# Will this change to a Trainium2 kernel pass its check?

The kernel runs 3 model parts in a row (unet, mamba780, pythia1b) on the 8 cores of one Trainium2 chip. It is written with Tile and Bass and kept as a source tree under src/, which a build step joins into one file. The check builds it, runs it in the instruction-level simulator with the race detector on, and compares the outputs with a reference. The source before the change passes.

## The change

~~~diff
--- a/src/common/consts.py
+++ b/src/common/consts.py
@@ -44,5 +44,7 @@
     v.tensor_reduce(m["sel4"], m["identf"].rearrange("p (g k) -> p k g", g=4), AX.X, ALU.add).then_inc(s.dve)
     v.wait_ge(s.dve, n.dve + 10)
     v.tensor_copy(m["sel4b"], m["sel4"]).then_inc(s.dve)
-    return n._replace(dve=n.dve + 11, pool=n.pool + 11)
+    v.wait_ge(s.pool, n.pool + 10)
+    v.tensor_copy(m["trib"], m["tri"]).then_inc(s.dve)
+    return n._replace(dve=n.dve + 12, pool=n.pool + 11)
 
--- a/src/common/kit.py
+++ b/src/common/kit.py
@@ -17,9 +17,9 @@
         self.pe, self.act, self.dve, self.pool = (tc.alloc_semaphore(f"{n}_at") for n in ("pe", "act", "dve", "pool"))
         self.par = [tc.alloc_semaphore(f"par{i}") for i in range(5)]
         self.ring = [tc.alloc_semaphore(f"ring{i}") for i in range(RING)]
-        self.sent, self.gone = (tc.alloc_semaphore(n) for n in ("sent", "gone"))
+        self.sent, self.gone, self.settled = (tc.alloc_semaphore(n) for n in ("sent", "gone", "settled"))
         self.recv = [tc.alloc_semaphore(f"recv{i}", fresh=True) for i in range(LANES)]
-        self.credit = [tc.alloc_semaphore(f"credit{i}", fresh=True) for i in range(3)]
+        self.credit = [tc.alloc_semaphore(f"credit{i}", fresh=True) for i in range(4)]
 def whole(tensor):
     return tensor[tuple(slice(None) for _ in tensor.shape)]
 class Kit:
--- a/src/mamba/block.py
+++ b/src/mamba/block.py
@@ -1,22 +1,23 @@
 from src.common import exchange
 from src.mamba import handover, out, prenorm, proj, ssd
-def run(kit, n):
-    m, s, g = kit.m, kit.s, kit.nc.gpsimd
+def project(kit, n):
     xg_at = n.dve + 2
     n = prenorm.run(kit, n)
-    n = proj.run(kit, n, xg_at)
+    return proj.run(kit, n, xg_at)
+def scan(kit, n):
+    m, s, g = kit.m, kit.s, kit.nc.gpsimd
     n = ssd.states(kit, n)
     n = ssd.chunk(kit, n, 0, n.pool)
     n = ssd.values(kit, n, 0)
+    first = n.pool
     n = handover.block(kit, n, 2, (1, 2))
-    n = ssd.chunk(kit, n, 1, n.pool - 2)
+    n = ssd.chunk(kit, n, 1, first)
+    n = out.run(kit, n, 2, 7)
     n = ssd.values(kit, n, 1)
-    for b, banks in ((0, (6, 7)), (1, (3, 4)), (3, (6, 7))):
-        n = handover.block(kit, n, b, banks)
-    g.wait_ge(s.pe, n.pe)
-    exchange.grant(kit, 2, [m["Z2"], m["Z0"], m["Z1"]])
-    n = out.run(kit, n, 2, 0)
-    n = ssd.chunk(kit, n, 2, n.pool - 3)
-    n = out.run(kit, n, 0, 1)
-    return out.run(kit, n, 1, 2)
+    for b in (0, 1, 3):
+        n = handover.block(kit, n, b, (1, 2))
+    g.wait_ge(s.act, n.act)
+    exchange.grant(kit, 3, [m["Z0"], m["Z1"]])
+    exchange.grant(kit, 0, [m["GP"]])
+    return n
 
--- a/src/mamba/config.py
+++ b/src/mamba/config.py
@@ -11,5 +11,5 @@
 }
 GA, GO, TV, TP = 0, 12, 15, 27
 ORDER = (2, 0, 1)
-PG, Z, DT, U, WO, END = 33, 39, 45, 51, 57, 58
+PG, Z, DT, U, WO, END = 34, 40, 46, 52, 58, 59
 
--- a/src/mamba/handover.py
+++ b/src/mamba/handover.py
@@ -2,6 +2,7 @@
 from src.mamba.config import COLS
 def block(kit, n, b, banks):
     nc, m, s = kit.nc, kit.m, kit.s
+    a, g = nc.scalar, nc.gpsimd
     y = m["y0n"][:, b, 0:1280].rearrange("p (r x) -> p r x", x=160)
     nc.tensor.wait_ge(s.act, n.act)
     nc.tensor.wait_ge(s.dve, n.dve)
@@ -13,21 +14,20 @@
             mm = nc.tensor.transpose(out, m["G0"][:, 5 * half + k, 128 * b : 128 * b + 128], m["identb"])
         mm.then_inc(s.pe)
     first, second = (kit.psb(i)[:, 0:640].rearrange("p (t k) -> p t k", k=128) for i in banks)
-    nc.scalar.wait_ge(s.pe, n.pe + 1)
-    nc.scalar.copy(y[:, 0:5, 0:128], first).then_inc(s.act)
-    nc.vector.wait_ge(s.pe, n.pe + 2)
-    nc.vector.tensor_copy(y[:, 5:8, 0:128], second[:, 0:3]).then_inc(s.dve)
-    for a in range(2):
-        nc.vector.tensor_copy(y[:, :, 128 + 16 * a : 144 + 16 * a], second[:, 3 + a].rearrange("p (r k) -> p r k", r=8)).then_inc(s.dve)
-    g = nc.gpsimd
-    g.wait_ge(s.act, n.act + 1)
-    g.wait_ge(s.dve, n.dve + 3)
+    a.wait_ge(s.pe, n.pe + 1)
+    a.copy(y[:, 0:5, 0:128], first).then_inc(s.act)
+    a.wait_ge(s.pe, n.pe + 2)
+    a.copy(y[:, 5:8, 0:128], second[:, 0:3]).then_inc(s.act)
+    for i in range(2):
+        a.copy(y[:, :, 128 + 16 * i : 144 + 16 * i], second[:, 3 + i].rearrange("p (r k) -> p r k", r=8)).then_inc(s.act)
+    n = n._replace(pe=n.pe + 2, act=n.act + 4)
     if b == 3:
-        return n._replace(pe=n.pe + 2, act=n.act + 1, dve=n.dve + 3)
+        return n
+    g.wait_ge(s.act, n.act)
     g.tensor_copy(m["y0n"][:, b, 1280:1536], m["y0n"][:, b, 0:256]).then_inc(s.pool)
     g.wait_ge(s.pool, n.pool + 1)
     g.tensor_copy(m["xres"][:, b], m["y0n"][:, b, bass.ds(kit.core["gpsimd"] * COLS, COLS)]).then_inc(s.pool)
-    return n._replace(pe=n.pe + 2, act=n.act + 1, dve=n.dve + 3, pool=n.pool + 2)
+    return n._replace(pool=n.pool + 2)
 def store(kit):
     out = kit.outs[0].rearrange("(b p) c -> p b c", p=128)
     kit.nc.sync.dma_start(out=out, in_=kit.m["y0n"][:, :, 0:1280])
--- a/src/mamba/out.py
+++ b/src/mamba/out.py
@@ -27,7 +27,7 @@
     v.wait_ge(s.pool, n.pool + 1)
     v.wait_ge(s.pe, n.pe + 1)
     v.scalar_tensor_tensor(m["yo"][:, b], ps, r[:, 1:2], m["xres"][:, b], ALU.mult, ALU.add).then_inc(s.dve)
-    g.wait_ge(s.credit[2], 32)
+    g.wait_ge(*((s.credit[2], 32) if b == 2 else (s.credit[3], 16)))
     g.wait_ge(s.dve, n.dve + 3)
     exchange.send(kit, ZLANE[b], m[f"Z{b}"], m["yo"][:, b])
     return n._replace(pe=n.pe + 1, dve=n.dve + 3, pool=n.pool + 1, sent=n.sent + 16)
--- a/src/mamba/plan.py
+++ b/src/mamba/plan.py
@@ -1,59 +1,62 @@
-from src.common.arena import BF16, F32, M_OUT, M_PRE, M_PROJ, M_SSD, P_LN, U_AT, U_IN, U_O
+from src.common.arena import BF16, F32, M_OUT, M_PRE, M_PROJ, M_SSD, P_AT, P_END, U_IN, U_O
 D = 168064
 S = 5120
 V = 69824
+C = 209312
 ROWS = [
     ("mz", 51200, (128, 12, 392), BF16, U_IN, M_PROJ),
     ("mu", 60608, (128, 12, 384), BF16, U_IN, M_PROJ),
     ("mpg", V, (128, 12, 256), BF16, U_IN, M_PROJ),
     ("mwo", 76928, (128, 24, 192), BF16, U_IN, M_OUT),
     ("G0", 30720, (128, 10, 512), BF16, U_O, M_SSD),
-    ("y0n", D, (128, 4, 1536), BF16, M_SSD, M_OUT),
+    ("y0n", D, (128, 4, 1536), BF16, M_SSD, P_END),
     ("xg", D + 12288, (128, 12, 384), BF16, M_PRE, M_PROJ),
     ("up", D + 21504, (128, 5, 388), BF16, M_PROJ, M_PROJ),
-    ("uS", D + 25408, (128, 5, 384), BF16, M_PROJ, M_SSD),
-    ("sz", D + 29248, (128, 3, 384), BF16, M_PROJ, M_SSD),
+    ("uS", D + 25408, (128, 5, 384), BF16, M_PROJ, P_AT),
+    ("sz", D + 29248, (128, 3, 384), BF16, M_PROJ, P_AT),
     ("rbc", D + 31552, (128, 384), F32, M_PRE, M_PROJ),
-    ("t1", D + 33088, (128, 384), F32, M_SSD, M_SSD),
-    ("yb", D + 34624, (128, 384), BF16, M_SSD, M_SSD),
+    ("t1", D + 33088, (128, 384), F32, M_SSD, P_AT),
+    ("yb", D + 34624, (128, 384), BF16, M_SSD, P_AT),
     ("sqb", 40960, (128, 10, 384), BF16, M_PRE, M_PRE),
     ("dup", D, (128, 384), BF16, M_PRE, M_PRE),
     ("dg", 0, (128, 20, 128), BF16, M_PRE, M_PROJ),
     ("mrows", 50560, (128, 128), BF16, U_IN, M_PRE),
-    ("pm", S, (128, 36), F32, M_PRE, M_SSD),
+    ("pm", S, (128, 36), F32, M_PRE, P_AT),
     ("rst", S + 160, (128, 3), F32, M_PRE, M_PROJ),
-    ("mrs", S + 192, (128, 3, 2), F32, M_OUT, M_OUT),
+    ("mrs", S + 192, (128, 3, 2), F32, M_OUT, P_AT),
     ("dtb", 50816, (128, 6), BF16, U_IN, M_PROJ),
     ("alog", 50848, (128, 6), BF16, U_IN, M_PROJ),
-    ("skp", 50880, (128, 6), BF16, U_IN, M_SSD),
+    ("skp", 50880, (128, 6), BF16, U_IN, P_AT),
     ("aneg", S + 320, (128, 6), F32, M_PRE, M_PROJ),
     ("wts", S + 352, (128, 10), BF16, M_PRE, M_PRE),
     ("dx", S + 384, (128, 3, 6), F32, M_PROJ, M_PROJ),
     ("dl", S + 480, (128, 3, 6), F32, M_PROJ, M_PROJ),
-    ("dt", S + 576, (128, 3, 6), F32, M_PROJ, M_SSD),
+    ("dt", S + 576, (128, 3, 6), F32, M_PROJ, P_AT),
     ("dA", S + 672, (128, 3, 6), F32, M_PROJ, M_SSD),
     ("lr", S + 768, (128, 3, 6), F32, M_PROJ, M_SSD),
-    ("nlr", S + 864, (128, 3, 6), F32, M_PROJ, M_SSD),
-    ("elr", S + 960, (128, 3, 6), F32, M_PROJ, M_SSD),
+    ("nlr", S + 864, (128, 3, 6), F32, M_PROJ, P_AT),
+    ("elr", S + 960, (128, 3, 6), F32, M_PROJ, P_AT),
     ("dte", S + 1056, (128, 3, 6), F32, M_PROJ, M_SSD),
-    ("ec", S + 1152, (128, 3, 6), F32, M_PROJ, M_SSD),
-    ("vT", S + 1312, (128, 3, 384), BF16, M_PROJ, M_SSD),
-    ("vdt", S + 3616, (128, 3, 384), BF16, M_PROJ, M_SSD),
-    ("vs", S + 5920, (128, 3, 384), BF16, M_PROJ, M_SSD),
-    ("fd", S + 8224, (128, 6, 128), BF16, M_PROJ, M_SSD),
-    ("lk", 47136, (128, 2, 6, 128), BF16, M_PROJ, M_SSD),
+    ("ec", S + 1152, (128, 3, 6), F32, M_PROJ, P_AT),
+    ("dAb", C, (128, 2, 18), BF16, M_PROJ, P_AT),
+    ("trib", C + 96, (128, 128), BF16, U_IN, P_AT),
+    ("vT", S + 1312, (128, 3, 384), BF16, M_PROJ, P_AT),
+    ("vdt", S + 3616, (128, 3, 384), BF16, M_PROJ, P_AT),
+    ("vs", S + 5920, (128, 3, 384), BF16, M_PROJ, P_AT),
+    ("fd", S + 8224, (128, 6, 128), BF16, M_PROJ, P_AT),
+    ("lk", 47136, (128, 2, 6, 128), BF16, M_PROJ, P_AT),
     ("vde", V, (128, 2, 384), BF16, M_SSD, M_SSD),
     ("pn", V + 1536, (128, 2, 128), BF16, M_SSD, M_SSD),
-    ("gT", V + 2048, (128, 3, 128), BF16, M_SSD, M_SSD),
-    ("H", V + 2816, (128, 2, 384), BF16, M_SSD, M_SSD),
-    ("ys", V + 4352, (128, 3, 400), BF16, M_SSD, M_SSD),
+    ("gT", V + 2048, (128, 3, 128), BF16, M_SSD, P_AT),
+    ("H", V + 2816, (128, 2, 384), BF16, M_SSD, P_AT),
+    ("ys", V + 4352, (128, 3, 400), BF16, M_SSD, P_AT),
     ("Y2", 40960, (128, 8, 386), BF16, M_PROJ, M_OUT),
-    ("Y0", D + 12288, (128, 8, 386), BF16, M_SSD, M_OUT),
-    ("Y1", 60608, (128, 8, 386), BF16, M_SSD, M_OUT),
-    ("xres", 66784, (128, 3, 192), BF16, M_SSD, M_OUT),
-    ("yo", 67936, (128, 3, 192), BF16, M_SSD, M_OUT),
-    ("Z2", 27648, (128, 8, 192), BF16, M_OUT, P_LN),
-    ("Z0", 30720, (128, 8, 192), BF16, M_OUT, P_LN),
-    ("Z1", 0, (128, 8, 192), BF16, M_OUT, P_LN),
+    ("Y0", D + 12288, (128, 8, 386), BF16, M_SSD, P_AT),
+    ("Y1", D + 18464, (128, 8, 386), BF16, M_SSD, P_AT),
+    ("xres", C + 352, (128, 3, 192), BF16, M_SSD, P_AT),
+    ("yo", C + 1504, (128, 3, 192), BF16, M_SSD, P_AT),
+    ("Z2", 27648, (128, 8, 192), BF16, M_OUT, P_END),
+    ("Z0", 30720, (128, 8, 192), BF16, M_OUT, P_END),
+    ("Z1", 0, (128, 8, 192), BF16, M_OUT, P_END),
 ]
 
--- a/src/mamba/proj.py
+++ b/src/mamba/proj.py
@@ -2,7 +2,7 @@
 from src.common.kit import ACT, ALU
 from src.mamba import prenorm
 from src.mamba.config import DT, PG, U, Z
-PE_END, ACT_END, DVE_END, POOL_END = 22, 26, 29, 3
+PE_END, ACT_END, DVE_END, POOL_END = 22, 26, 32, 3
 Z_PE, Z_ACT, Z_DVE = {2: 4, 0: 6, 1: 8}, {2: 3, 0: 5, 1: 6}, {2: 2, 0: 4, 1: 5}
 Z_BANK = {2: 2, 0: 3, 1: 4}
 def weights(kit, first):
@@ -35,7 +35,9 @@
     for i, bank in enumerate(banks):
         for h in range(3):
             ps = kit.ps[bank][:, 128 * h : 128 * h + 128]
-            nc.tensor.matmul(ps, m["dA"][:, b, 3 * i + h : 3 * i + h + 1].to_broadcast([128, 128]), m["tri"], start=True, stop=False)
+            for half in range(2):
+                col = 6 * b + 3 * i + h
+                nc.tensor.matmul(ps, m["dAb"][:, half, col : col + 1].to_broadcast([128, 128]), m["trib"], start=half == 0, stop=False)
             mm = nc.tensor.matmul(ps, m["identb"], m["fence"], start=False, stop=True)
         mm.then_inc(kit.s.pe)
 def run_pe(kit, n, xg_at):
@@ -65,22 +67,23 @@
         mm = pe.matmul(kit.ps[7][:, part], m["uS"][:, 3, part], m["uS"][:, 4, part], start=True, stop=True)
     mm.then_inc(s.pe)
     turn(kit, 5, 3, (0, 1))
+    tile(kit, 1, m["mu"], 128)
     dve(7)
     flat = m["dA"].rearrange("p b h -> p (b h)")
     pe.matmul(kit.ps[6][:, 0:18], m["tri"], flat, start=True, stop=True)
     pe.matmul(kit.ps[6][:, 32:50], m["onesf"][:, 0:1].to_broadcast([128, 128]), flat, start=True, stop=True).then_inc(s.pe)
-    tile(kit, 1, m["mu"], 128)
     dve(8)
     act(3)
     conv(kit, 2, 0)
     act(6)
+    dve(11)
     decays(kit, (3, 4), 2)
     tile(kit, 0, m["mu"], 256)
     dve(12)
     conv(kit, 1, 1)
     act(21)
     turn(kit, 2, 0, (0, 1, 2))
-    dve(20)
+    dve(23)
     act(11)
     conv(kit, 5, 2)
     act(22)
@@ -98,7 +101,7 @@
         dve(Z_DVE[b])
         a.activation(m["sz"][:, b], kit.ps[Z_BANK[b]][:, 0:384], ACT.Silu, scale=m["rst"][:, b : b + 1]).then_inc(s.act)
     def by_position(group, bank, k):
-        dve(23 + 3 * k)
+        dve(26 + 3 * k)
         a.copy(m["vT"][:, :, 128 * k : 128 * k + 128], kit.psb(bank)[:, 0:384].rearrange("p (b c) -> p b c", b=3)).then_inc(s.act)
     silu_conv(5, 5, 3)
     silu_gate(2)
@@ -116,7 +119,7 @@
     pe(11)
     a.copy(m["pn"].rearrange("p b c -> p (b c)"), kit.psb(5)[:, 0:256]).then_inc(s.act)
     flat = lambda name: m[name].rearrange("p b h -> p (b h)")
-    dve(11)
+    dve(15)
     a.activation(flat("ec"), kit.ps[6][:, 32:50], ACT.Exp).then_inc(s.act)
     a.activation(flat("elr"), flat("lr"), ACT.Exp).then_inc(s.act)
     a.activation(flat("dte"), flat("dte"), ACT.Exp).then_inc(s.act)
@@ -167,23 +170,30 @@
     v.tensor_tensor(m["dA"], m["dt"], m["aneg"].unsqueeze(1).to_broadcast([128, 3, 6]), ALU.mult).then_inc(s.dve)
     scaled(9, 0, 0)
     flat = lambda name: m[name].rearrange("p b h -> p (b h)")
-    pe(12)
+    v.wait_ge(s.dve, n.dve + 7)
+    v.tensor_copy(m["dAb"][:, 0], flat("dA")).then_inc(s.dve)
+    v.wait_ge(s.dve, n.dve + 9)
+    v.tensor_tensor(flat("dx"), flat("dA"), m["dAb"][:, 0], ALU.subtract).then_inc(s.dve)
+    v.wait_ge(s.dve, n.dve + 10)
+    v.tensor_copy(m["dAb"][:, 1], flat("dx")).then_inc(s.dve)
+    scaled(12, 1, 1)
+    pe(13)
     v.tensor_copy(flat("lr"), kit.ps[6][:, 0:18]).then_inc(s.dve)
     v.tensor_scalar_mul(flat("nlr"), kit.ps[6][:, 0:18], -1.0).then_inc(s.dve)
-    v.wait_ge(s.dve, n.dve + 9)
+    v.wait_ge(s.dve, n.dve + 13)
     v.tensor_tensor(flat("dte"), kit.ps[6][:, 32:50], flat("lr"), ALU.subtract).then_inc(s.dve)
-    scaled(13, 1, 1)
     act(14)
     v.tensor_tensor(m["dte"], m["dte"], m["dt"], ALU.mult).then_inc(s.dve)
     links(kit, 2, 0, n.act + 14)
     scaled(17, 0, 2)
-    v.wait_ge(s.dve, n.dve + 13)
+    v.wait_ge(s.dve, n.dve + 16)
     factors(0, 2, 19)
     factors(1, 1, 21)
     factors(2, 5, 22)
 def run_pool(kit, n):
-    kit.nc.gpsimd.wait_ge(kit.s.pe, n.pe + 17)
+    kit.nc.gpsimd.wait_ge(kit.s.pe, n.pe + 20)
     exchange.grant(kit, 1, [kit.m["Y2"], kit.m["Y0"], kit.m["Y1"]])
+    exchange.grant(kit, 2, [kit.m["Z2"]])
     for k in range(3):
         kit.nc.gpsimd.wait_ge(kit.s.act, n.act + (23, 25, 26)[k])
         skip(kit, 2, slice(128 * k, 128 * k + 128), 2 * k, 2)
--- a/src/pythia/block.py
+++ b/src/pythia/block.py
@@ -1,20 +1,26 @@
+from src.mamba import out, ssd
 from src.pythia import attn, ffn, final, norm
-def run(kit, n):
+def project(kit, n):
     ready = n.dve + 24
     n = norm.run(kit, n)
     n = attn.project(kit, n, ready)
-    qkv = n
-    n = ffn.up(kit, n, ready + 16)
+    return ffn.up(kit, n, ready + 16), n
+def attend(kit, n, qkv, values):
     up = n
     n = attn.combine(kit, n, qkv.act, qkv.dve)
-    n = attn.scores(kit, n, n.dve)
+    combined = n.dve
+    n = ssd.chunk(kit, n, 2, values)
+    n = attn.scores(kit, n, combined)
     n = attn.turn(kit, n)
     n = ffn.hidden(kit, n, up.act, up.dve)
     hid = n.act - 1
     n = attn.softmax(kit, n)
+    n = out.run(kit, n, 0, 0)
     ffn.down(kit, hid)
     n = attn.weighted(kit, n)
     n = attn.values(kit, n, n.dve)
-    n = ffn.attended(kit, n, n.dve)
+    mixed = n.dve
+    n = out.run(kit, n, 1, 0)
+    n = ffn.attended(kit, n, mixed)
     return final.run(kit, n)
 
--- a/src/pythia/config.py
+++ b/src/pythia/config.py
@@ -17,5 +17,5 @@
 }
 PARAMS = (("g_a", 16), ("b_a", 16), ("g_m", 16), ("b_m", 16), ("b_o", 16), ("b_down", 16), ("b_up", 8))
 GA, BA, GM, BM, BO, BD, BU = 0, 16, 32, 48, 64, 80, 96
-K, V, QKV, UP, OUT, DOWN, END = 32, 58, 59, 62, 66, 67, 70
+K, V, QKV, UP, OUT, DOWN, END = 32, 33, 59, 62, 66, 67, 71
 
--- a/src/pythia/ffn.py
+++ b/src/pythia/ffn.py
@@ -39,10 +39,10 @@
     return mm
 def down(kit, act):
     pe, m, s = kit.nc.tensor, kit.m, kit.s
-    for load in range(DOWN, DOWN + 3):
+    for load in range(DOWN, DOWN + 4):
         pe.wait_ge(s.ring[load % 8], 16 * (load // 8 + 1))
     pe.wait_ge(s.act, act)
-    rows = [m["pdA"][:, 0], m["pdA"][:, 1], m["pdB"][:, 0]] + [m["pdC"][:, k] for k in range(5)]
+    rows = [m[name][:, k] for name, count in (("pdA", 2), ("pdB", 1), ("pdC", 2), ("pdD", 3)) for k in range(count)]
     for k in range(8):
         product(kit, k, m["hid"][:, k], rows[k], k in (6, 7))
 def attended(kit, n, dve):
--- a/src/pythia/norm.py
+++ b/src/pythia/norm.py
@@ -36,6 +36,7 @@
     v.bn_aggr(st[:, 24:26], st[:, 0:24]).then_inc(s.dve)
     v.wait_ge(s.dve, n.dve + 5)
     v.tensor_scalar_add(st[:, 26:27], st[:, 25:26], EPS).then_inc(s.dve)
+    nc.gpsimd.wait_ge(s.pool, n.pool)
     nc.gpsimd.wait_ge(s.dve, n.dve + 6)
     nc.gpsimd.tensor_tensor(st[:, 27:28], st[:, 26:27], m["mhalf"][R], ALU.pow).then_inc(s.pool)
     rows = kit.ps[4][:, 0:64].rearrange("p (i k) -> p i k", i=2)
--- a/src/pythia/plan.py
+++ b/src/pythia/plan.py
@@ -10,33 +10,34 @@
     ("pwo", 86144, (128, 2, 2048), BF16, M_SSD, P_FF),
     ("pdB", 94336, (128, 1, 2048), BF16, M_SSD, P_FF),
     ("pdA", 51200, (128, 2, 2048), BF16, M_SSD, P_FF),
-    ("pdC", 180352, (128, 5, 2048), BF16, P_LN, P_FF),
+    ("pdC", 60608, (128, 2, 2048), BF16, M_SSD, P_FF),
+    ("pdD", 110720, (128, 3, 2048), BF16, P_AT, P_FF),
     ("prows", C, (128, 128), BF16, U_IN, P_LN),
     ("brow", C + 256, (1, 768), BF16, U_IN, P_QKV),
     ("cs", C + 1792, (128, 2, 32), BF16, U_IN, P_QKV),
     ("pp", C + 1920, (128, 112), F32, U_O, P_END),
     ("xh", 3072, (128, 12, 32), F32, P_LN, P_LN),
-    ("xs", 4608, (128, 12, 32), BF16, P_LN, P_END),
-    ("hA", 5376, (128, 16, 32), BF16, P_LN, P_QKV),
-    ("hM", 6400, (128, 16, 32), BF16, P_LN, P_FF),
-    ("qT", 7424, (128, 2, 32), BF16, P_QKV, P_AT),
-    ("qkvT", 7552, (128, 6, 32), F32, P_QKV, P_AT),
-    ("sall", 8320, (32, 132), F32, P_QKV, P_AT),
-    ("pr", 8864, (32, 132), F32, P_AT, P_AT),
-    ("pTb", 9408, (128, 32), BF16, P_AT, P_AT),
-    ("mixT", 9472, (128, 2, 32), BF16, P_AT, P_FF),
-    ("sx", 9600, (32, 8), F32, P_AT, P_AT),
-    ("s32", 9632, (128, 32), F32, P_AT, P_AT),
-    ("prod", 9760, (128, 2, 32), F32, P_QKV, P_AT),
-    ("lst", 10016, (128, 32), F32, P_LN, P_LN),
-    ("dsb", 10144, (128, 2048), BF16, P_FF, P_FF),
-    ("qkvp", T, (128, 3, 256), BF16, P_QKV, P_QKV),
-    ("rt", T + 1536, (128, 4, 2, 32), F32, P_QKV, P_QKV),
-    ("upS", T + 2560, (128, 1024), BF16, P_FF, P_FF),
-    ("pre", T + 4608, (128, 8, 32), F32, P_FF, P_FF),
-    ("hid", T + 5632, (128, 8, 32), BF16, P_FF, P_FF),
-    ("part", T + 6144, (128, 16, 24), BF16, P_END, P_END),
-    ("fin", T + 6912, (128, 16, 24), BF16, P_END, P_END),
+    ("xs", 192704, (128, 12, 32), BF16, P_LN, P_END),
+    ("hA", 68800, (128, 16, 32), BF16, P_LN, P_QKV),
+    ("hM", 69824, (128, 16, 32), BF16, P_LN, P_FF),
+    ("lst", 211968, (128, 32), F32, P_LN, P_LN),
+    ("qkvp", 199616, (128, 3, 256), BF16, P_QKV, P_QKV),
+    ("rt", 59392, (128, 4, 2, 32), F32, P_QKV, P_QKV),
+    ("qT", 4608, (128, 2, 32), BF16, P_QKV, P_AT),
+    ("s32", 4736, (128, 32), F32, P_QKV, P_AT),
+    ("prod", 4864, (128, 2, 32), F32, P_QKV, P_AT),
+    ("qkvT", 39936, (128, 6, 32), F32, P_QKV, P_AT),
+    ("pTb", 40704, (128, 32), BF16, P_AT, P_AT),
+    ("mixT", 40768, (128, 2, 32), BF16, P_AT, P_FF),
+    ("sx", 40896, (32, 8), F32, P_AT, P_AT),
+    ("sall", 70848, (32, 132), F32, P_AT, P_AT),
+    ("pr", 68800, (32, 132), F32, P_AT, P_AT),
+    ("upS", T, (128, 1024), BF16, P_QKV, P_FF),
+    ("dsb", T + 2048, (128, 2048), BF16, P_FF, P_FF),
+    ("pre", 3072, (128, 8, 32), F32, P_AT, P_FF),
+    ("hid", 4096, (128, 8, 32), BF16, P_AT, P_FF),
+    ("part", 59392, (128, 16, 24), BF16, P_END, P_END),
+    ("fin", 3072, (128, 16, 24), BF16, P_END, P_END),
     ("orow", T, (24, 2048), BF16, P_END, P_END),
     ("bsum", C + 2368, (128, 16), F32, U_O, P_END),
     ("GP", 33792, (128, 8, 384), BF16, P_LN, P_END),
--- a/src/pythia/weights.py
+++ b/src/pythia/weights.py
@@ -12,7 +12,7 @@
 def rest(kit, name, at):
     m, ins = kit.m, kit.ins
     down = stream.rows(ins["pythia1b_w_down"])
-    src = {"pwo": stream.rows(ins["pythia1b_w_o"]), "pdA": down[:, 0:2], "pdB": down[:, 2:3], "pdC": down[:, 3:8]}
+    src = {"pwo": stream.rows(ins["pythia1b_w_o"]), "pdA": down[:, 0:2], "pdB": down[:, 2:3], "pdC": down[:, 3:5], "pdD": down[:, 5:8]}
     return stream.issue(kit, at, [(m[name], src[name])])
 PARAM_LOADS = len(PARAMS) + 5
 def parameters(kit):
--- a/src/schedule.py
+++ b/src/schedule.py
@@ -1,6 +1,6 @@
 from src.common import consts, exchange, pe, stream
 from src.common.kit import N
-from src.mamba import block, handover, out, prenorm
+from src.mamba import block, handover, out, prenorm, proj
 from src.mamba import plan as mamba_plan
 from src.mamba import weights as mamba_weights
 from src.pythia import block as pythia_block
@@ -10,6 +10,7 @@
 from src.pythia.config import END, K, OUT, V
 from src.unet import attn, conv, intake, output, weights
 from src.unet import plan as unet_plan
+GRANTS = 8
 ROWS = [*consts.ROWS, *unet_plan.ROWS, *mamba_plan.ROWS, *pythia_plan.ROWS]
 def early_loads(kit):
     recv = kit.s.recv
@@ -18,11 +19,11 @@
     mamba_weights.params(kit)
     stream.hold(kit, recv[2], 64)
     pythia_weights.cache(kit, "pK", K)
+    pythia_weights.cache(kit, "pV", V)
     pythia_weights.parameters(kit)
     stream.hold(kit, recv[2], 112)
     mamba_weights.run(kit)
     stream.hold(kit, recv[5], 48)
-    pythia_weights.cache(kit, "pV", V)
     pythia_weights.first(kit)
 def unet(kit, n):
     n = consts.build(kit, n)
@@ -34,31 +35,45 @@
     n = cache.turn(kit, n, range(3), (2, 6))
     n = output.run(kit, n)
     return cache.turn(kit, n, range(3, 6), (2, 6))
+def settle(kit, n):
+    g, s = kit.nc.gpsimd, kit.s
+    for lane, count in ((6, 64), (5, 64), (7, 16), (0, 128)):
+        g.wait_ge(s.recv[lane], count)
+    g.wait_ge(s.sent, n.sent)
+    g.wait_ge(s.gone, 16 * GRANTS)
+    for i in range(8):
+        g.wait_ge(s.ring[i], 16 * ((END - 1 - i) // 8 + 1))
+    g.sem_inc(s.settled, 1)
 def run(kit):
-    g, s = kit.nc.gpsimd, kit.s
-    with kit.tc.tile_critical(name="all"):
+    s, m, done = kit.s, kit.m, {}
+    with kit.tc.tile_critical(name="all", done=done):
         n = unet(kit, N())
         turned = n.pe
         n = norm.setup(kit, n, 4)
         n = prenorm.setup(kit, n)
         pe.warm(kit, 1, 20)
+        n = block.project(kit, n)
         stream.hold(kit, s.pe, turned)
         at = pythia_weights.rest(kit, "pwo", OUT)
         at = pythia_weights.rest(kit, "pdB", at)
-        n = block.run(kit, n)
-        exchange.grant(kit, 0, [kit.m["GP"]])
-        stream.hold(kit, s.pe, n.pe)
-        at = pythia_weights.rest(kit, "pdA", at)
-        pythia_weights.rest(kit, "pdC", at)
-        n = pythia_block.run(kit, n)
-        for lane, count in ((6, 64), (5, 64), (7, 16), (0, 128)):
-            g.wait_ge(s.recv[lane], count)
-        g.wait_ge(s.sent, n.sent)
-        g.wait_ge(s.gone, 112)
-        for i in range(8):
-            g.wait_ge(s.ring[i], 16 * ((END - 1 - i) // 8 + 1))
+        for name, group in (("pdA", 8), ("pdC", 17)):
+            stream.hold(kit, s.pe, n.pe - proj.PE_END + group)
+            at = pythia_weights.rest(kit, name, at)
+        n = block.scan(kit, n)
+        values = n.pool - 4
+        rows = n
+        n, qkv = pythia_block.project(kit, n)
+        stream.hold(kit, s.pe, qkv.pe)
+        pythia_weights.rest(kit, "pdD", at)
+        n = pythia_block.attend(kit, n, qkv, values)
+        settle(kit, n)
+        done[s.act, rows.act] = [m["y0n"]]
+        done[s.pool, rows.pool] = [m["y0n"]]
+        done[s.act, n.act] = done[s.dve, n.dve] = [m["orow"]]
+        done[s.pool, n.pool] = []
+        done[s.settled, 1] = [ap for name, ap in m.items() if name not in ("y0n", "orow")] + kit.ps
     handover.store(kit)
     for b in range(3):
         out.store(kit, b)
-    kit.nc.sync.dma_start(out=kit.outs[2], in_=kit.m["orow"])
+    kit.nc.sync.dma_start(out=kit.outs[2], in_=m["orow"])
 
--- a/src/unet/conv.py
+++ b/src/unet/conv.py
@@ -85,7 +85,7 @@
     n = groupnorm.moments(kit, n._replace(pe=n.pe + 4, act=n.act + 1, dve=at + 1), 0, 2)
     gain, shift = ((G2, B2), (G3, B3))[rnd - 1]
     n = groupnorm.affine(kit, n, m["pc"][:, gain], m["pc"][:, shift], m["aff"][:, rnd], banks[4], EPS, IDLE[rnd - 1])
-    pe_warm.warm(kit, IDLE[rnd - 1], 14)
+    pe_warm.warm(kit, IDLE[rnd - 1], 16)
     g.wait_ge(s.dve, n.dve)
     share.affine(kit, rnd)
     return n._replace(sent=n.sent + (144 if rnd == 2 else 96))
--- a/src/unet/intake.py
+++ b/src/unet/intake.py
@@ -11,25 +11,24 @@
         v.memset(ap, 0.0).then_inc(s.dve)
     nc.tensor.wait_ge(s.pool, consts.IDENT)
     nc.tensor.wait_ge(s.ring[X], 16)
-    for lo, hi, ps in ((0, 128, main), (128, 160, rem)):
+    for lo, hi, ps in ((128, 160, rem), (0, 128, main)):
         for b in range(4):
             mm = nc.tensor.transpose(ps[:, 128 * b : 128 * b + 128], m["xo"][:, b, lo:hi], m["identb"])
         mm.then_inc(s.pe)
-    for group, dst, ps in ((1, m["hs"][:, 0:512], main), (2, m["hr"], rem)):
+    for group, dst, ps in ((1, m["hr"], rem), (2, m["hs"][:, 0:512], main)):
         a.wait_ge(s.pe, n.pe + group)
         a.copy(dst, ps).then_inc(s.act)
     v.wait_ge(s.dve, n.dve + 1)
     v.wait_ge(s.act, n.act + 1)
+    v.bn_stats(m["bn"][0:32, 1, 0:6], m["hr"]).then_inc(s.dve)
+    v.wait_ge(s.act, n.act + 2)
     v.bn_stats(m["bn"][:, 0, 0:6], m["hs"][:, 0:512]).then_inc(s.dve)
-    v.wait_ge(s.act, n.act + 2)
-    v.bn_stats(m["bn"][0:32, 1, 0:6], m["hr"]).then_inc(s.dve)
-    for count, send in ((1, share.main), (2, share.rem)):
-        g.wait_ge(s.act, n.act + count)
-        for i in range(2):
-            send(kit, 0, i)
-    n = n._replace(pe=n.pe + 2, act=n.act + 2, dve=n.dve + 5, sent=n.sent + 64)
-    n = groupnorm.moments(kit, n, 0, 1)
-    return groupnorm.moments(kit, n, 1, 1)
+    g.wait_ge(s.act, n.act + 2)
+    share.rem(kit, 0, 0)
+    share.main(kit, 0, 0)
+    n = n._replace(pe=n.pe + 2, act=n.act + 2, dve=n.dve + 5, sent=n.sent + 32)
+    n = groupnorm.moments(kit, n, 1, 1)
+    return groupnorm.moments(kit, n, 0, 1)
 def parameters(kit, n):
     nc, m, s = kit.nc, kit.m, kit.s
     v, k = nc.vector, len(PARAMS)
@@ -64,9 +63,11 @@
     n = groupnorm.affine(kit, n, m["pc"][:, G1], m["pc"][:, B1], m["aff"][:, 0], kit.ps[7][:, 256:264], EPS, 1)
     g.wait_ge(s.dve, n.dve)
     share.affine(kit, 0)
+    share.rem(kit, 0, 1)
+    share.main(kit, 0, 1)
     kit.core["gpsimd"] = g.partition_id()
-    n = head_parameters(kit, n._replace(sent=n.sent + 32))
-    pe_warm.warm(kit, 1, 14)
+    n = head_parameters(kit, n._replace(sent=n.sent + 64))
+    pe_warm.warm(kit, 1, 20)
     n = share.normalize(kit, n, 0)
     n = share.silu(kit, n, 0)
     g.wait_ge(s.dve, n.dve)
--- a/src/unet/weights.py
+++ b/src/unet/weights.py
@@ -22,6 +22,8 @@
 def convs(kit):
     begin(kit)
     conv(kit, "c1", C1)
+    for lane in range(3):
+        stream.hold(kit, kit.s.recv[lane], 32)
     conv(kit, "c2", C2)
 def heads(kit, name, at):
     core, loads = kit.core["sync"], []
~~~

## Review

No result has been printed yet; the diff moves many tiles, reorders mamba and pythia and adds a settled semaphore. Which lines of the memory plans set the placement that the moved tiles meet in the U-Net phases?

~~~text
$ cat -n src/unet/plan.py | sed -n '1,41p'
1	from src.common.arena import BF16, F32, U_AT, U_C1, U_C2, U_IN, U_O, U_QKV
2	D = 168064
3	E = D + 24576
4	ROWS = [
5	    ("c1", 0, (128, 30, 160), BF16, U_IN, U_C1),
6	    ("c2", 9600, (128, 30, 160), BF16, U_IN, U_C2),
7	    ("G", 19200, (128, 10, 512), BF16, U_IN, U_QKV),
8	    ("wq", 30720, (128, 10, 256), BF16, U_IN, U_QKV),
9	    ("wk", 35840, (128, 10, 256), BF16, U_IN, U_QKV),
10	    ("wv", 40960, (128, 10, 256), BF16, U_IN, U_QKV),
11	    ("wo", 46080, (128, 10, 160), BF16, U_IN, U_O),
12	    ("xo", 49280, (128, 4, 160), BF16, U_IN, U_C2),
13	    ("hp", D, (128, 10, 516), BF16, U_IN, U_QKV),
14	    ("Gm", D + 10336, (128, 8, 640), BF16, U_QKV, U_O),
15	    ("hs", 29440, (128, 640), BF16, U_IN, U_O),
16	    ("hr", D + 21824, (32, 512), BF16, U_IN, U_O),
17	    ("hx", D + 22848, (128, 10, 128), BF16, U_QKV, U_QKV),
18	    ("x2", E + 864, (128, 512), F32, U_C2, U_O),
19	    ("x2r", E + 2912, (32, 512), F32, U_C2, U_O),
20	    ("rp", E + 4960, (128, 512), F32, U_C1, U_O),
21	    ("urow", E + 7008, (6, 160), BF16, U_IN, U_IN),
22	    ("crow1", E + 7328, (2, 160), BF16, U_IN, U_C1),
23	    ("crow2", E + 7648, (1, 160), BF16, U_IN, U_C2),
24	    ("urow_o", E + 7968, (1, 160), BF16, U_IN, U_O),
25	    ("hrow", E + 8288, (30, 128), BF16, U_IN, U_IN),
26	    ("pc", E + 8544, (128, 6, 2), F32, U_IN, U_C2),
27	    ("ph", E + 8608, (128, 30), F32, U_IN, U_IN),
28	    ("po", E + 8736, (128, 3, 2), F32, U_IN, U_AT),
29	    ("bn", E + 8768, (128, 2, 12), F32, U_IN, U_C2),
30	    ("mv", E + 8864, (128, 2, 3), F32, U_IN, U_C2),
31	    ("gs", E + 8896, (4, 4), F32, U_IN, U_C2),
32	    ("aff", E + 8928, (128, 3, 2, 2), F32, U_IN, U_C2),
33	    ("AF", E + 8992, (128, 3, 10, 2), F32, U_IN, U_QKV),
34	    ("q", 0, (128, 640), BF16, U_QKV, U_AT),
35	    ("km", 1280, (128, 2, 512), BF16, U_QKV, U_AT),
36	    ("va", 3328, (128, 4, 256), BF16, U_QKV, U_AT),
37	    ("p", 5376, (128, 4, 512), BF16, U_AT, U_AT),
38	    ("pT", 9472, (128, 4, 512), BF16, U_AT, U_AT),
39	    ("mixn", 13568, (128, 5, 128), BF16, U_AT, U_O),
40	    ("smax", 14848, (128, 40), F32, U_AT, U_AT),
41	]
~~~

The U-Net plan places tiles up to E + 8992 = 201632, with last phases at most U_O. Which events does mamba projection count, and do the shifted wait numbers 11 and 15 of the change match its order?

~~~text
$ cat -n src/mamba/proj.py | sed -n '1,80p'
1	from src.common import exchange
2	from src.common.kit import ACT, ALU
3	from src.mamba import prenorm
4	from src.mamba.config import DT, PG, U, Z
5	PE_END, ACT_END, DVE_END, POOL_END = 22, 26, 29, 3
6	Z_PE, Z_ACT, Z_DVE = {2: 4, 0: 6, 1: 8}, {2: 3, 0: 5, 1: 6}, {2: 2, 0: 4, 1: 5}
7	Z_BANK = {2: 2, 0: 3, 1: 4}
8	def weights(kit, first):
9	    for load in range(first, first + 6):
10	        kit.nc.tensor.wait_ge(kit.s.ring[load % 8], 16 * (load // 8 + 1))
11	def tile(kit, bank, w, lo, xg_at=None):
12	    nc, m, s = kit.nc, kit.m, kit.s
13	    for t in range(12):
14	        if xg_at is not None:
15	            nc.tensor.wait_ge(s.dve, xg_at + t)
16	        mm = nc.tensor.matmul(kit.ps[bank][:, 0:384], w[:, t, lo : lo + 128], m["xg"][:, t], start=t == 0, stop=t == 11)
17	    mm.then_inc(s.pe)
18	def gate(kit, b):
19	    nc, m = kit.nc, kit.m
20	    for t in range(12):
21	        mm = nc.tensor.matmul(kit.ps[Z_BANK[b]][:, 0:390], m["xg"][:, t, 128 * b : 128 * b + 128], m["mz"][:, t, 0:390], start=t == 0, stop=t == 11)
22	    mm.then_inc(kit.s.pe)
23	def conv(kit, bank, k):
24	    nc, m = kit.nc, kit.m
25	    for j in range(4):
26	        mm = nc.tensor.matmul(kit.ps[bank][:, 0:384], m["dg"][:, 4 * k + j], m["up"][:, k, j : j + 384], start=j == 0, stop=j == 3)
27	    mm.then_inc(kit.s.pe)
28	def turn(kit, bank, k, chunks):
29	    nc, m = kit.nc, kit.m
30	    for i, b in enumerate(chunks):
31	        mm = nc.tensor.transpose(kit.psb(bank)[:, 128 * i : 128 * i + 128], m["uS"][:, k, 128 * b : 128 * b + 128], m["identb"])
32	    mm.then_inc(kit.s.pe)
33	def decays(kit, banks, b):
34	    nc, m = kit.nc, kit.m
35	    for i, bank in enumerate(banks):
36	        for h in range(3):
37	            ps = kit.ps[bank][:, 128 * h : 128 * h + 128]
38	            nc.tensor.matmul(ps, m["dA"][:, b, 3 * i + h : 3 * i + h + 1].to_broadcast([128, 128]), m["tri"], start=True, stop=False)
39	            mm = nc.tensor.matmul(ps, m["identb"], m["fence"], start=False, stop=True)
40	        mm.then_inc(kit.s.pe)
41	def run_pe(kit, n, xg_at):
42	    nc, m, s = kit.nc, kit.m, kit.s
43	    pe = nc.tensor
44	    act, dve = (lambda k: pe.wait_ge(s.act, n.act + k)), (lambda k: pe.wait_ge(s.dve, n.dve + k))
45	    weights(kit, PG)
46	    act(0)
47	    tile(kit, 0, m["mpg"], 0, xg_at)
48	    prenorm.row(kit, n._replace(pe=n.pe + 1))
49	    tile(kit, 1, m["mpg"], 128)
50	    weights(kit, Z)
51	    weights(kit, DT)
52	    gate(kit, 2)
53	    dve(1)
54	    conv(kit, 5, 3)
55	    gate(kit, 0)
56	    dve(3)
57	    act(1)
58	    conv(kit, 6, 4)
59	    gate(kit, 1)
60	    weights(kit, U)
61	    tile(kit, 0, m["mu"], 0)
62	    act(4)
63	    for b in range(3):
64	        part = slice(128 * b, 128 * b + 128)
65	        mm = pe.matmul(kit.ps[7][:, part], m["uS"][:, 3, part], m["uS"][:, 4, part], start=True, stop=True)
66	    mm.then_inc(s.pe)
67	    turn(kit, 5, 3, (0, 1))
68	    dve(7)
69	    flat = m["dA"].rearrange("p b h -> p (b h)")
70	    pe.matmul(kit.ps[6][:, 0:18], m["tri"], flat, start=True, stop=True)
71	    pe.matmul(kit.ps[6][:, 32:50], m["onesf"][:, 0:1].to_broadcast([128, 128]), flat, start=True, stop=True).then_inc(s.pe)
72	    tile(kit, 1, m["mu"], 128)
73	    dve(8)
74	    act(3)
75	    conv(kit, 2, 0)
76	    act(6)
77	    decays(kit, (3, 4), 2)
78	    tile(kit, 0, m["mu"], 256)
79	    dve(12)
80	    conv(kit, 1, 1)
~~~

Lines 41 to 80 make the new order 12 for tile mu 128 and 13 for the dA sums, and line 56 waits dve(3) before bank 1 returns. Which vector events, waits and pool grants stand in the last lines of the file?

~~~text
$ cat -n src/mamba/proj.py | sed -n '158,199p'
158	    act(1)
159	    scaled(1, 0, 3)
160	    step(2)
161	    scaled(3, 1, 4)
162	    step(0)
163	    step(1)
164	    act(9)
165	    v.scalar_tensor_tensor(m["dt"], m["dx"], 0.0, m["dl"], ALU.max, ALU.add).then_inc(s.dve)
166	    v.wait_ge(s.dve, n.dve + 6)
167	    v.tensor_tensor(m["dA"], m["dt"], m["aneg"].unsqueeze(1).to_broadcast([128, 3, 6]), ALU.mult).then_inc(s.dve)
168	    scaled(9, 0, 0)
169	    flat = lambda name: m[name].rearrange("p b h -> p (b h)")
170	    pe(12)
171	    v.tensor_copy(flat("lr"), kit.ps[6][:, 0:18]).then_inc(s.dve)
172	    v.tensor_scalar_mul(flat("nlr"), kit.ps[6][:, 0:18], -1.0).then_inc(s.dve)
173	    v.wait_ge(s.dve, n.dve + 9)
174	    v.tensor_tensor(flat("dte"), kit.ps[6][:, 32:50], flat("lr"), ALU.subtract).then_inc(s.dve)
175	    scaled(13, 1, 1)
176	    act(14)
177	    v.tensor_tensor(m["dte"], m["dte"], m["dt"], ALU.mult).then_inc(s.dve)
178	    links(kit, 2, 0, n.act + 14)
179	    scaled(17, 0, 2)
180	    v.wait_ge(s.dve, n.dve + 13)
181	    factors(0, 2, 19)
182	    factors(1, 1, 21)
183	    factors(2, 5, 22)
184	def run_pool(kit, n):
185	    kit.nc.gpsimd.wait_ge(kit.s.pe, n.pe + 17)
186	    exchange.grant(kit, 1, [kit.m["Y2"], kit.m["Y0"], kit.m["Y1"]])
187	    for k in range(3):
188	        kit.nc.gpsimd.wait_ge(kit.s.act, n.act + (23, 25, 26)[k])
189	        skip(kit, 2, slice(128 * k, 128 * k + 128), 2 * k, 2)
190	def skip(kit, b, cols, head, count):
191	    m, f = kit.m, kit.m["skp"][:, head : head + count].unsqueeze(2).to_broadcast([128, count, 64])
192	    heads = lambda ap: ap.rearrange("p (h e) -> p h e", h=count)
193	    kit.nc.gpsimd.tensor_tensor(heads(m["vs"][:, b, cols]), heads(m["vT"][:, b, cols]), f, ALU.mult).then_inc(kit.s.pool)
194	def run(kit, n, xg_at):
195	    run_pe(kit, n, xg_at)
196	    run_act(kit, n)
197	    run_dve(kit, n)
198	    run_pool(kit, n)
199	    return n._replace(pe=n.pe + PE_END, act=n.act + ACT_END, dve=n.dve + DVE_END, pool=n.pool + POOL_END)
~~~

Lines 158 to 182 put scaled(9) at 8, so new events 9 to 16 match the changed waits. Which banks, waits and tiles does the scan use, given chunk 2 now runs amid attention?

~~~text
$ cat -n src/mamba/ssd.py | sed -n '1,80p'
1	from src.common import exchange
2	from src.common.arena import F32
3	from src.common.kit import ACT, ALU
4	from src.mamba import proj
5	from src.mamba.config import GO, ORDER
6	LANE = {2: 3, 0: 4, 1: 2}
7	INSIDE, BEFORE, DECAY, TURNED = (0, 5, 0), (3, None, 3), (None, (1, 2), (1, 2)), (4, 4, 6)
8	def wide(col):
9	    return col.unsqueeze(2).to_broadcast([128, 6, 64])
10	def heads(ap):
11	    return ap.rearrange("p (h e) -> p h e", h=6)
12	def states(kit, n):
13	    nc, m, s = kit.nc, kit.m, kit.s
14	    v = nc.vector
15	    nc.tensor.wait_ge(s.act, n.act)
16	    nc.tensor.wait_ge(s.dve, n.dve)
17	    for b in range(2):
18	        mm = nc.tensor.matmul(kit.ps[6 + b][:, 0:384], m["pn"][:, b], m["vde"][:, b], start=True, stop=True)
19	    mm.then_inc(s.pe)
20	    v.wait_ge(s.pe, n.pe + 1)
21	    v.tensor_tensor(heads(m["t1"]), heads(kit.ps[6][:, 0:384]), wide(m["ec"][:, 1]), ALU.mult).then_inc(s.dve)
22	    v.wait_ge(s.dve, n.dve + 1)
23	    v.tensor_tensor(m["H"][:, 1], m["t1"], kit.ps[7][:, 0:384], ALU.add).then_inc(s.dve)
24	    nc.scalar.wait_ge(s.dve, n.dve + 1)
25	    nc.scalar.copy(m["H"][:, 0], kit.ps[6][:, 0:384]).then_inc(s.act)
26	    return n._replace(pe=n.pe + 1, act=n.act + 1, dve=n.dve + 2)
27	def values(kit, n, b):
28	    g, m, s = kit.nc.gpsimd, kit.m, kit.s
29	    g.tensor_tensor(heads(m["vdt"][:, b]), heads(m["vT"][:, b]), wide(m["dt"][:, b]), ALU.mult).then_inc(s.pool)
30	    proj.skip(kit, b, slice(0, 384), 0, 6)
31	    return n._replace(pool=n.pool + 2)
32	def quadratic(kit, n, i, values_at, links_at):
33	    nc, m, s = kit.nc, kit.m, kit.s
34	    pe, b = nc.tensor, ORDER[i]
35	    inside = kit.ps[INSIDE[i]][:, 0:384]
36	    pe.wait_ge(s.pool, values_at)
37	    pe.wait_ge(s.dve, links_at)
38	    pe.matmul(inside, m["identb"], m["vs"][:, b], start=True, stop=False)
39	    for h in range(6):
40	        part = slice(64 * h, 64 * h + 64)
41	        mm = pe.matmul(inside[:, part], m["lk"][:, i % 2, h], m["vdt"][:, b, part], start=False, stop=h == 5)
42	    mm.then_inc(s.pe)
43	    if b:
44	        pe.matmul(kit.ps[BEFORE[i]][:, 0:384], m["uS"][:, 4, 128 * b : 128 * b + 128], m["H"][:, b - 1], start=True, stop=True).then_inc(s.pe)
45	def gated(kit, n, i, groups):
46	    v, m, s = kit.nc.vector, kit.m, kit.s
47	    b = ORDER[i]
48	    inside = kit.ps[INSIDE[i]][:, 0:384]
49	    v.wait_ge(s.pe, groups[-1])
50	    if b:
51	        v.tensor_tensor(heads(m["t1"]), heads(kit.ps[BEFORE[i]][:, 0:384]), wide(m["elr"][:, b]), ALU.mult).then_inc(s.dve)
52	        v.wait_ge(s.dve, n.dve + 1)
53	        v.tensor_tensor(m["t1"], m["t1"], inside, ALU.add).then_inc(s.dve)
54	        v.wait_ge(s.dve, n.dve + 2)
55	        v.tensor_tensor(m["yb"], m["t1"], m["sz"][:, b], ALU.mult).then_inc(s.dve)
56	    else:
57	        v.tensor_tensor(m["yb"], inside, m["sz"][:, b], ALU.mult).then_inc(s.dve)
58	    return n._replace(dve=n.dve + (3 if b else 1))
59	def chunk(kit, n, i, values_at):
60	    nc, m, s = kit.nc, kit.m, kit.s
61	    pe, v, g, b = nc.tensor, nc.vector, nc.gpsimd, ORDER[i]
62	    if i:
63	        pe.wait_ge(s.act, n.act)
64	        pe.wait_ge(s.dve, n.dve)
65	        proj.decays(kit, DECAY[i], b)
66	        kit.nc.scalar.wait_ge(s.dve, n.dve)
67	        proj.fades(kit, n, b, (1, 2), DECAY[i])
68	        proj.links(kit, b, i % 2, n.act)
69	        n = n._replace(pe=n.pe + 2, act=n.act + 6, dve=n.dve + 6)
70	    quadratic(kit, n, i, values_at, n.dve)
71	    groups = [n.pe + 1, n.pe + 2] if b else [n.pe + 1]
72	    n = gated(kit, n, i, groups)._replace(pe=groups[-1])
73	    ys = m["ys"][:, i]
74	    nc.scalar.wait_ge(s.dve, n.dve)
75	    nc.scalar.activation(m["t1"], m["yb"], ACT.Square, accum_out=ys[:, 384:386].bitcast(F32)).then_inc(s.act)
76	    pe.wait_ge(s.dve, n.dve)
77	    ps = kit.psb(TURNED[i])
78	    for k in range(3):
79	        mm = pe.transpose(ps[:, 128 * k : 128 * k + 128], m["yb"][:, 128 * k : 128 * k + 128], m["identb"])
80	    mm.then_inc(s.pe)
~~~

The scan file shows the banks and waits of states, chunk and values. Which lines of the attention file use which banks and event numbers around combine, scores and turn?

~~~text
$ cat -n src/pythia/attn.py | sed -n '1,80p'
1	from src.common.kit import ACT, ALU, AX
2	from src.pythia.config import FIRST, QKV, V
3	from src.pythia.weights import PARAM_LOADS
4	def project(kit, n, ready):
5	    nc, m, s = kit.nc, kit.m, kit.s
6	    v, pe = nc.vector, nc.tensor
7	    halves = ((kit.ps[5], 0, 512), (kit.ps[6][:, 0:256], 512, 768))
8	    for load in range(QKV, QKV + 3):
9	        pe.wait_ge(s.ring[load % 8], 16 * (load // 8 + 1))
10	    pe.wait_ge(s.par[4], 16 * PARAM_LOADS)
11	    for t in range(16):
12	        pe.wait_ge(s.dve, ready - 15 + t)
13	        g = slice(32 * (t % 4), 32 * (t % 4) + 32)
14	        for ps, a, b in halves:
15	            pe.matmul(ps[g], m["hA"][:, t], m["pqkv"][:, t, a:b], start=t < 4, stop=t >= 12 and t % 4 != 0)
16	    for ps, a, b in halves:
17	        mm = pe.matmul(ps[0:32], m["ones"][0:1, 0:32], m["brow"][:, a:b], start=False, stop=True)
18	    mm.then_inc(s.pe)
19	    qk = kit.ps[5].rearrange("p (i e) -> p i e", i=2)
20	    lo, hi = qk[:, :, 0:32], qk[:, :, 32:64]
21	    cos, sin = (m["cs"][:, i : i + 1].to_broadcast([128, 2, 32]) for i in range(2))
22	    v.wait_ge(s.pe, n.pe + 1)
23	    for i, (a, b) in enumerate(((lo, cos), (hi, sin), (hi, cos), (lo, sin))):
24	        v.tensor_tensor(m["rt"][:, i], a, b, ALU.mult).then_inc(s.dve)
25	    v.tensor_copy(m["qkvp"][:, 0:2, 64:256], qk[:, :, 64:256]).then_inc(s.dve)
26	    v.wait_ge(s.dve, n.dve + 4)
27	    v.tensor_tensor(m["qkvp"][:, 0:2, 0:32], m["rt"][:, 0], m["rt"][:, 1], ALU.subtract).then_inc(s.dve)
28	    v.tensor_tensor(m["qkvp"][:, 0:2, 32:64], m["rt"][:, 2], m["rt"][:, 3], ALU.add).then_inc(s.dve)
29	    nc.scalar.wait_ge(s.pe, n.pe + 1)
30	    nc.scalar.copy(m["qkvp"][:, 2], kit.ps[6][:, 0:256]).then_inc(s.act)
31	    return n._replace(pe=n.pe + 1, act=n.act + 1, dve=n.dve + 7)
32	def combine(kit, n, act, dve):
33	    nc, m, s = kit.nc, kit.m, kit.s
34	    v = nc.vector
35	    flat, ps = m["qkvp"].rearrange("p k e -> p (k e)"), kit.ps[4][:, 0:192]
36	    nc.tensor.wait_ge(s.act, act)
37	    nc.tensor.wait_ge(s.dve, dve)
38	    for i in range(6):
39	        mm = nc.tensor.matmul(ps[:, 32 * i : 32 * i + 32], flat[:, 128 * i : 128 * i + 128], m["sel4b"], start=True, stop=True)
40	    mm.then_inc(s.pe)
41	    v.wait_ge(s.pe, n.pe + 1)
42	    v.tensor_copy(m["qT"], ps[:, 0:64].rearrange("p (e t) -> p e t", e=2)).then_inc(s.dve)
43	    v.tensor_copy(m["qkvT"].rearrange("p k t -> p (k t)"), ps).then_inc(s.dve)
44	    v.memset(m["s32"], 0.0).then_inc(s.dve)
45	    v.wait_ge(s.dve, n.dve + 2)
46	    v.tensor_tensor(m["prod"], m["qkvT"][:, 0:2], m["qkvT"][:, 2:4], ALU.mult).then_inc(s.dve)
47	    return n._replace(pe=n.pe + 1, dve=n.dve + 4)
48	def scores(kit, n, dve):
49	    nc, m, s = kit.nc, kit.m, kit.s
50	    pe, out = nc.tensor, kit.ps[5][:, 0:32]
51	    pe.wait_ge(s.dve, dve - 3)
52	    for b in range(24):
53	        t = FIRST + b
54	        for e in range(2):
55	            pe.matmul(out[:, t : t + 1], m["KT"][:, b, e], m["qT"][:, e, t : t + 1], start=e == 0, stop=e == 1)
56	    pe.wait_ge(s.dve, dve)
57	    for e in range(2):
58	        mm = pe.matmul(kit.ps[6][0:32, 256:257], m["prod"][:, e], m["onesf"][:, 0:1], start=e == 0, stop=e == 1)
59	    mm.then_inc(s.pe)
60	    return n._replace(pe=n.pe + 1)
61	def turn(kit, n):
62	    nc, m, s = kit.nc, kit.m, kit.s
63	    v = nc.vector
64	    v.wait_ge(s.pe, n.pe)
65	    v.tensor_copy(m["s32"][:, FIRST:], kit.ps[5][:, FIRST:32]).then_inc(s.dve)
66	    nc.tensor.wait_ge(s.dve, n.dve + 1)
67	    nc.tensor.transpose(kit.ps[6][0:32, 0:128], m["s32"], m["identf"]).then_inc(s.pe)
68	    v.wait_ge(s.pe, n.pe + 1)
69	    v.tensor_copy(m["sall"][:, 0:128], kit.ps[6][0:32, 0:128]).then_inc(s.dve)
70	    v.tensor_copy(m["sall"][:, 128:129], kit.ps[6][0:32, 256:257]).then_inc(s.dve)
71	    return n._replace(pe=n.pe + 1, dve=n.dve + 3)
72	def softmax(kit, n):
73	    nc, m, s = kit.nc, kit.m, kit.s
74	    v, sx, p = nc.vector, m["sx"], m["pr"][:, 0:129]
75	    v.wait_ge(s.dve, n.dve)
76	    v.tensor_reduce(sx[:, 0:1], m["sall"][:, 0:129], AX.X, ALU.max, negate=True).then_inc(s.dve)
77	    v.wait_ge(s.dve, n.dve + 1)
78	    v.tensor_scalar_mul(sx[:, 1:2], sx[:, 0:1], 0.0625).then_inc(s.dve)
79	    nc.scalar.wait_ge(s.dve, n.dve + 2)
80	    nc.scalar.activation(p, m["sall"][:, 0:129], ACT.Exp, bias=sx[:, 1:2], scale=0.0625, accum_out=sx[:, 2:3]).then_inc(s.act)
~~~

Chunk 2 takes banks 0, 3, 1, 2 and 6, combine takes bank 4 and scores banks 5 and 6; turn rewrites bank 6 after chunk 2. How does the tail of chunk read bank TURNED[2] = 6, and which engine's event covers it?

~~~text
$ cat -n src/mamba/ssd.py | sed -n '80,89p'
80	    mm.then_inc(s.pe)
81	    v.wait_ge(s.pe, n.pe + 1)
82	    for k in range(3):
83	        part = slice(128 * k, 128 * k + 128)
84	        v.tensor_scalar_mul(ys[:, part], ps[:, part], m["pm"][:, GO + k : GO + k + 1]).then_inc(s.dve)
85	    g.wait_ge(s.credit[1], 32)
86	    g.wait_ge(s.act, n.act + 1)
87	    g.wait_ge(s.dve, n.dve + 3)
88	    exchange.send(kit, LANE[b], m[f"Y{b}"].bitcast(F32), ys[:, 0:386].bitcast(F32))
89	    return n._replace(pe=n.pe + 1, act=n.act + 1, dve=n.dve + 3, sent=n.sent + 16)
~~~

The tail of chunk shows who reads the turned bank and when the send is issued. Which lines of src/ use credits, grants, recv counts and holds, so that credit[3] at 16 and eight grants can be decided?

~~~text
$ grep -rnE 'credit|grant\(|recv\[|recv,|hold\(|s\.gone|done' src
src/mamba/proj.py:186:    exchange.grant(kit, 1, [kit.m["Y2"], kit.m["Y0"], kit.m["Y1"]])
src/mamba/handover.py:9:        nc.tensor.wait_ge(s.recv[6], 48)
src/mamba/block.py:17:    exchange.grant(kit, 2, [m["Z2"], m["Z0"], m["Z1"]])
src/mamba/ssd.py:85:    g.wait_ge(s.credit[1], 32)
src/mamba/out.py:12:    v.wait_ge(s.recv[LANE[b]], GATHERED[b])
src/mamba/out.py:19:    pe.wait_ge(s.recv[LANE[b]], GATHERED[b])
src/mamba/out.py:30:    g.wait_ge(s.credit[2], 32)
src/mamba/prenorm.py:33:        engine.wait_ge(s.recv[5], 48)
src/pythia/norm.py:22:        engine.wait_ge(s.recv[5], 64)
src/pythia/final.py:7:    g.wait_ge(s.credit[0], 48)
src/pythia/final.py:13:    pe.wait_ge(s.recv[0], 128)
src/schedule.py:19:    stream.hold(kit, recv[2], 64)
src/schedule.py:22:    stream.hold(kit, recv[2], 112)
src/schedule.py:24:    stream.hold(kit, recv[5], 48)
src/schedule.py:45:        stream.hold(kit, s.pe, turned)
src/schedule.py:49:        exchange.grant(kit, 0, [kit.m["GP"]])
src/schedule.py:50:        stream.hold(kit, s.pe, n.pe)
src/schedule.py:55:            g.wait_ge(s.recv[lane], count)
src/schedule.py:57:        g.wait_ge(s.gone, 112)
src/common/kit.py:22:        self.credit = [tc.alloc_semaphore(f"credit{i}", fresh=True) for i in range(3)]
src/common/stream.py:2:def hold(kit, sem, value):
src/common/exchange.py:1:def grant(kit, which, bufs):
src/common/exchange.py:2:    kit.nc.gpsimd.remote_sem_update_broadcast(kit.s.credit[which], kit.s.gone, release=bufs)
src/common/exchange.py:4:    kit.nc.gpsimd.remote_dma_broadcast_einops(dst, src, remote_sem=kit.s.recv[lane], local_sem=kit.s.sent, repeat=pattern, sizes=sizes or None)
src/unet/intake.py:73:    exchange.grant(kit, 0, [m["G"]])
src/unet/output.py:9:    pe.wait_ge(s.recv[2], 128)
src/unet/output.py:10:    pe.wait_ge(s.recv[3], 16)
src/unet/output.py:24:    pe.wait_ge(s.recv[4], 16)
src/unet/output.py:41:    g.wait_ge(s.credit[2], 16)
src/unet/attn.py:155:    exchange.grant(kit, 1, [m["Gm"]])
src/unet/attn.py:159:    exchange.grant(kit, 2, [m["G0"]])
src/unet/attn.py:160:    g.wait_ge(s.credit[1], 16)
src/unet/conv.py:72:    g.wait_ge(s.credit[0], 16 * rnd)
src/unet/conv.py:97:    exchange.grant(kit, 0, [kit.m["G"]])
src/unet/share.py:30:    v.wait_ge(s.recv[2], COUNT[rnd])
src/unet/share.py:32:        v.wait_ge(s.recv[i], COUNT[rnd])
~~~

Credits 0 and 1 also serve the U-Net, each full grant adds 16, and Z2 at 27648 now is granted before the handover waits recv[6]; hs at 29440 lies inside Z2. Which tiles does the U-Net output send on lanes 5 and 6, and what waits for these reads?

~~~text
$ cat -n src/unet/output.py | sed -n '1,47p'
1	from src.common import exchange
2	from src.common.kit import ALU
3	from src.unet import conv
4	from src.unet.config import WO
5	def project(kit, n):
6	    nc, m, s = kit.nc, kit.m, kit.s
7	    pe, w = nc.tensor, m["wo"]
8	    mine, other = kit.ps[0], kit.ps[3][0:32]
9	    pe.wait_ge(s.recv[2], 128)
10	    pe.wait_ge(s.recv[3], 16)
11	    pe.wait_ge(s.ring[WO % 8], 16 * (WO // 8 + 1))
12	    for t in range(8):
13	        g = slice(32 * (t % 4), 32 * (t % 4) + 32)
14	        mm = pe.matmul(kit.ps[1][g], w[:, t, 128:160], m["Gm"][:, t, 0:512], start=t < 4, stop=t >= 4)
15	    mm.then_inc(s.pe)
16	    nc.scalar.wait_ge(s.pe, n.pe + 1)
17	    nc.scalar.copy(m["rp"], kit.ps[1]).then_inc(s.act)
18	    conv.bias(kit, mine, m["urow_o"], slice(0, 128), 512, start=True, stop=False)
19	    for t in range(8):
20	        pe.matmul(mine, w[:, t, 0:128], m["Gm"][:, t, 0:512], start=False, stop=False)
21	    pe.wait_ge(s.act, n.act + 1)
22	    pe.matmul(other, m["sel4"], m["rp"], start=True, stop=False)
23	    conv.bias(kit, other, m["urow_o"], slice(128, 160), 512, start=False, stop=False)
24	    pe.wait_ge(s.recv[4], 16)
25	    for out, cols in ((mine, slice(0, 128)), (other, slice(128, 160))):
26	        for t in (8, 9):
27	            mm = pe.matmul(out, w[:, t, cols], m["Gm"][:, 4 * t - 32 : 4 * t - 28, 512:640], start=False, stop=t == 9)
28	        mm.then_inc(s.pe)
29	def run(kit, n):
30	    nc, m, s = kit.nc, kit.m, kit.s
31	    v, g = nc.vector, nc.gpsimd
32	    project(kit, n)
33	    v.wait_ge(s.sent, n.sent)
34	    for group, dst, ps, x in (
35	        (2, m["hs"][:, 0:384], kit.ps[0][:, 0:384], m["x2"][:, 0:384]),
36	        (3, m["hr"], kit.ps[3][0:32], m["x2r"]),
37	        (3, m["hs"][:, 384:512], kit.ps[0][:, 384:512], m["x2"][:, 384:512]),
38	    ):
39	        v.wait_ge(s.pe, n.pe + group)
40	        v.tensor_tensor(dst, ps, x, ALU.add).then_inc(s.dve)
41	    g.wait_ge(s.credit[2], 16)
42	    for lane, lo, hi, first in ((5, 0, 384, 1), (6, 384, 512, 3)):
43	        g.wait_ge(s.dve, n.dve + first)
44	        exchange.send(kit, lane, m["G0"][:, 0:8, lo:hi], m["hs"][:, lo:hi])
45	        g.wait_ge(s.dve, n.dve + 2)
46	        exchange.send_rem(kit, lane, m["G0"][:, :, lo:hi], m["hr"][:, lo:hi])
47	    return n._replace(pe=n.pe + 3, act=n.act + 1, dve=n.dve + 3, sent=n.sent + 96)
~~~

Line 44 sends hs columns 384 to 512 on lane 6, bytes 29440 + 768 = 30208 to 30464, inside Z2 (27648 to 30720). Which lines of src/ wait for sent, read hs or hr, or condition the recv[6] wait, so that this send is finished before grant 2 now?

~~~text
$ grep -rnE 's\.sent|"hs"\]|"hr"\]|if b == 3|if b in|recv\[[56]\]|sent=' src
src/mamba/handover.py:8:    if b == 3:
src/mamba/handover.py:9:        nc.tensor.wait_ge(s.recv[6], 48)
src/mamba/handover.py:25:    if b == 3:
src/mamba/ssd.py:89:    return n._replace(pe=n.pe + 1, act=n.act + 1, dve=n.dve + 3, sent=n.sent + 16)
src/mamba/out.py:33:    return n._replace(pe=n.pe + 1, dve=n.dve + 3, pool=n.pool + 1, sent=n.sent + 16)
src/mamba/prenorm.py:33:        engine.wait_ge(s.recv[5], 48)
src/mamba/prenorm.py:44:    v.wait_ge(s.sent, n.sent)
src/pythia/norm.py:22:        engine.wait_ge(s.recv[5], 64)
src/pythia/final.py:28:    return n._replace(pe=n.pe + 3, act=n.act + 1, dve=n.dve + 2, sent=n.sent + 16)
src/schedule.py:24:    stream.hold(kit, recv[5], 48)
src/schedule.py:56:        g.wait_ge(s.sent, n.sent)
src/common/exchange.py:4:    kit.nc.gpsimd.remote_dma_broadcast_einops(dst, src, remote_sem=kit.s.recv[lane], local_sem=kit.s.sent, repeat=pattern, sizes=sizes or None)
src/unet/intake.py:18:    for group, dst, ps in ((1, m["hs"][:, 0:512], main), (2, m["hr"], rem)):
src/unet/intake.py:23:    v.bn_stats(m["bn"][:, 0, 0:6], m["hs"][:, 0:512]).then_inc(s.dve)
src/unet/intake.py:25:    v.bn_stats(m["bn"][0:32, 1, 0:6], m["hr"]).then_inc(s.dve)
src/unet/intake.py:30:    n = n._replace(pe=n.pe + 2, act=n.act + 2, dve=n.dve + 5, sent=n.sent + 64)
src/unet/intake.py:68:    n = head_parameters(kit, n._replace(sent=n.sent + 32))
src/unet/output.py:33:    v.wait_ge(s.sent, n.sent)
src/unet/output.py:35:        (2, m["hs"][:, 0:384], kit.ps[0][:, 0:384], m["x2"][:, 0:384]),
src/unet/output.py:36:        (3, m["hr"], kit.ps[3][0:32], m["x2r"]),
src/unet/output.py:37:        (3, m["hs"][:, 384:512], kit.ps[0][:, 384:512], m["x2"][:, 384:512]),
src/unet/output.py:44:        exchange.send(kit, lane, m["G0"][:, 0:8, lo:hi], m["hs"][:, lo:hi])
src/unet/output.py:46:        exchange.send_rem(kit, lane, m["G0"][:, :, lo:hi], m["hr"][:, lo:hi])
src/unet/output.py:47:    return n._replace(pe=n.pe + 3, act=n.act + 1, dve=n.dve + 3, sent=n.sent + 96)
src/unet/attn.py:107:        a.activation(m["hs"][:, 128 * b : 128 * b + 128], kit.psb(4 + b % 2)[:, 512:640], ACT.Identity, bias=m["po"][:, BV, b // 4 : b // 4 + 1]).then_inc(s.act)
src/unet/attn.py:114:    a.wait_ge(s.sent, n.sent)
src/unet/attn.py:163:        exchange.send(kit, lane, m["Gm"][:, :, lo:hi], m["hs"][:, lo:hi])
src/unet/conv.py:62:    v.wait_ge(s.sent, n.sent)
src/unet/conv.py:64:    v.tensor_copy(m["hs"][:, 0:cut], p0).then_inc(s.dve)
src/unet/conv.py:69:    v.tensor_copy(m["hr"], rem).then_inc(s.dve)
src/unet/conv.py:78:    a.wait_ge(s.sent, n.sent)
src/unet/conv.py:80:    a.copy(m["hs"][:, cut:512], p1).then_inc(s.act)
src/unet/conv.py:84:    v.bn_stats(m["bn"][:, 0, 6:12], m["hs"][:, cut:512]).then_inc(s.dve)
src/unet/conv.py:91:    return n._replace(sent=n.sent + (144 if rnd == 2 else 96))
src/unet/share.py:23:    send_main(kit, rnd, i, kit.m["G"][:, :, lo:hi], kit.m["hs"][:, lo:hi])
src/unet/share.py:26:    send_rem(kit, rnd, i, kit.m["G"][:, :, lo:hi], kit.m["hr"][:, lo:hi])
~~~

Line 44 of src/mamba/prenorm.py makes the vector engine wait for all sends counted so far, which closes the hs reads before grant 2. Scores line 58 writes bank 6 column 256 after waiting combined only, while chunk 2 line 84 reads bank 6 on the vector engine. Do the docs state that a PSUM bank written by one engine and read by another at other columns counts as a race?

~~~text
$ grep -rnE '([Ss]ame|whole|shared?|one) (PSUM|psum) bank|PSUM bank.*(race|collision|conflict|engine|concurrent)|bank[- ](collision|conflict|granular|level)|(race|races).*PSUM bank' docs
(library or docs, not printed)
~~~

The docs listing states that a tensor-engine write and a vector-engine read of one PSUM bank and quadrant at once is a collision, whatever the columns. Scores and the tail of chunk 2 meet that rule in bank 6; that the detector applies it to unordered pairs is likely but unseen. Does the check report a race on that bank?

## Verdict

1. The change moves tiles, splits the dA matmul into BF16 halves, grants Z2 early, puts chunk 2 and two out runs inside attention, and adds a done map.
2. Projection counts hold: tensor groups 12 and 13 swap; src/mamba/proj.py, as patched, gives vector events 9 to 16 matching the new waits.
3. Grant 2 now precedes the recv[6] wait, and hs (29440) lies in Z2 (27648 to 30720). Line 44 of src/mamba/prenorm.py waits s.sent, which likely closes it. Credit 3 has one grant, 16; eight grants are listed.
4. pdA, pdC and pdD wait for groups 8 and 17 and for qkv.pe, after mz, mu and pqkv are read.
5. The largest risk is bank 6. TURNED[2] is 6: the vector engine reads it at src/mamba/ssd.py line 84. Scores follows and waits only for combined, an older vector count, then line 58 of src/pythia/attn.py writes bank 6, partitions 0 to 32, column 256. Before, chunk 2 ended ahead of norm. Now nothing orders the pair; columns differ, but the docs call this a bank collision. It likely fires.
6. Open: the done map; final.py and groupnorm.py were not read.

Forecast: data race.

## The check

~~~text
tile_stack_unet_mamba780_pythia1b.py: 36 modules, 1820 lines
E   concourse.bass_interp.WorkerRaceCondition: Worker process crashed during simulation: 1 (exit code 1), 2 (exit code 1), 3 (exit code 1), 4 (exit code 1), 5 (exit code 1), 6 (exit code 1), 7 (exit code 1), 8 (exit code 1)
E   Worker 1 raised bass_rust.PsumBankConflict: PSUM bank conflict (core 0): PE WRITE(bank6) and the earlier DVE READ(bank6) both use PSUM bank 6, partitions 0-31, and nothing orders them: the earlier instruction is DVE instruction #318 and engine PE is only synchronized with DVE instructions through #317. Two engines may not access one 2048-byte PSUM bank within the same 32-partition quadrant at the same time, reads included and whether or not their bytes overlap (here partitions 0-127 on DVE and 0-31 on PE): the bank is one single-ported RAM per partition and the hardware does not arbitrate. On trn2 the NEFF runs to completion and NRT reports TRAINIUM_NC_ERROR_TYPE_PSUM_COLLISION (NRT_EXEC_COMPLETED_WITH_ERR, code 1004), a colliding read can return corrupted data and a colliding Activation or DVE write is mostly dropped; measured for every pairing of a PE write, an Activation read or write and a DVE read or write in one block, clean across quadrants and across banks. Order the two with a semaphore wait, or put them on different banks. (neuron-cc's scheduler fences such pairs, in a 
E   Prior Instruction I-2511 : DVE TensorScalarPtr wait:S[pe_at]>=110 out=[dt.bfloat16@timed_kernel/ys_187_set+800:[[1200, 128], [1, 128]]] in=[dt.bfloat16@bank6_set:[[1024, 128], [1, 128]], dt.float32@timed_kernel/pm_159_set+12:[[36, 128], [1, 1]]] op0=AluOpType.mult reverse0=False op1=AluOpType.bypass reverse1=False apply_transpose=False is_tensor_scalar_addr=False is_scalar_tensor_tensor=False is_tensor_tensor_scan=False negate_second_output=False  update:S[dve_at]++1 layer=timed_kernel
E   Current Instruction I-2568 :  PE Matmult wait:S[dve_at]>=308 out=[dt.float32@bank6_set+256:[[512, 32], [1, 1]]] in=[dt.float32@timed_kernel/onesf_99_set:[[32, 128], [1, 1]], dt.float32@timed_kernel/prod_219_set:[[64, 128], [1, 32]]] start_tensor_calc=True stop_tensor_calc=False tile_size=(128, 32) tile_position=(0, 0)  layer=timed_kernel
E   Prior READ AP: PhysicalAccessPattern(ap=[[1024, 128], [1, 128]], offset=0, dtype=dt.bfloat16, dynamic_ap_info=None, memref='bank6', memsetref='bank6_set', shape_register=None, bass_ap=None)
E   Current WRITE AP: PhysicalAccessPattern(ap=[[512, 32], [1, 1]], offset=256, dtype=dt.float32, dynamic_ap_info=None, memref='bank6', memsetref='bank6_set', shape_register=None, bass_ap=None)
E   Prior Instruction Traceback:
E     File "test_sim_stack_unet_mamba780_pythia1b.py", line 1161, in test_tile_stack_unet_mamba780_pythia1b
E       _rtest()
E     File "test_sim_stack_unet_mamba780_pythia1b.py", line 867, in test_tile_stack_unet_mamba780_pythia1b
E       _ret = tile_stack_unet_mamba780_pythia1b_kernel(tc, ins, outs)
E     File "src/main.py:10, in tile_stack_unet_mamba780_pythia1b_kernel
E       schedule__run(kit)
E     File "src/schedule.py:68, in schedule__run
E       n = pythia_block__attend(kit, n, qkv, values)
E     File "src/pythia/block.py:12, in pythia_block__attend
E       n = mamba_ssd__chunk(kit, n, 2, values)
E     File "src/mamba/ssd.py:84, in mamba_ssd__chunk
E       v.tensor_scalar_mul(ys[:, part], ps[:, part], m["pm"][:, mamba_config__GO + k : mamba_config__GO + k + 1]).then_inc(s.dve)
E   Current Instruction Traceback:
E     File "test_sim_stack_unet_mamba780_pythia1b.py", line 1161, in test_tile_stack_unet_mamba780_pythia1b
E       _rtest()
E     File "test_sim_stack_unet_mamba780_pythia1b.py", line 867, in test_tile_stack_unet_mamba780_pythia1b
E       _ret = tile_stack_unet_mamba780_pythia1b_kernel(tc, ins, outs)
E     File "src/main.py:10, in tile_stack_unet_mamba780_pythia1b_kernel
E       schedule__run(kit)
E     File "src/schedule.py:68, in schedule__run
E       n = pythia_block__attend(kit, n, qkv, values)
E     File "src/pythia/block.py:13, in pythia_block__attend
E       n = pythia_attn__scores(kit, n, combined)
E     File "src/pythia/attn.py:58, in pythia_attn__scores
E       mm = pe.matmul(kit.ps[6][0:32, 256:257], m["prod"][:, e], m["onesf"][:, 0:1], start=e == 0, stop=e == 1)
E   (The other workers' errors are in this exception's `raised`, and on stderr.)
1 failed
~~~

## Finding the cause

The check stops at scores line 58 writing bank 6 while event 318 of the vector engine, ssd.py line 84, is unordered; the tensor engine knows events through 317. Which lines of src/ use bank 4 or bank 6, so that another bank for chunk 2's transposes can be judged?

~~~text
$ grep -rnE 'psb?\[?\(?[46]\b|TURNED|psb\(bank\)|BANKS|banks\[|range\(3, 6\)' src
src/mamba/proj.py:31:        mm = nc.tensor.transpose(kit.psb(bank)[:, 128 * i : 128 * i + 128], m["uS"][:, k, 128 * b : 128 * b + 128], m["identb"])
src/mamba/proj.py:73:    pe.matmul(kit.ps[6][:, 0:18], m["tri"], flat, start=True, stop=True)
src/mamba/proj.py:74:    pe.matmul(kit.ps[6][:, 32:50], m["onesf"][:, 0:1].to_broadcast([128, 128]), flat, start=True, stop=True).then_inc(s.pe)
src/mamba/proj.py:105:        a.copy(m["vT"][:, :, 128 * k : 128 * k + 128], kit.psb(bank)[:, 0:384].rearrange("p (b c) -> p b c", b=3)).then_inc(s.act)
src/mamba/proj.py:123:    a.activation(flat("ec"), kit.ps[6][:, 32:50], ACT.Exp).then_inc(s.act)
src/mamba/proj.py:139:            a.activation(m["fd"][:, 3 * i + h], kit.ps[banks[i]][:, 128 * h : 128 * h + 128], ACT.Exp, bias=bias).then_inc(s.act)
src/mamba/proj.py:159:            val = kit.psb(bank)[:, 128 * b : 128 * b + 128].rearrange("p (h e) -> p h e", h=2)
src/mamba/proj.py:181:    v.tensor_copy(flat("lr"), kit.ps[6][:, 0:18]).then_inc(s.dve)
src/mamba/proj.py:182:    v.tensor_scalar_mul(flat("nlr"), kit.ps[6][:, 0:18], -1.0).then_inc(s.dve)
src/mamba/proj.py:184:    v.tensor_tensor(flat("dte"), kit.ps[6][:, 32:50], flat("lr"), ALU.subtract).then_inc(s.dve)
src/mamba/handover.py:13:            out = kit.psb(banks[half])[:, 128 * k : 128 * k + 128]
src/mamba/ssd.py:7:INSIDE, BEFORE, DECAY, TURNED = (0, 5, 0), (3, None, 3), (None, (1, 2), (1, 2)), (4, 4, 6)
src/mamba/ssd.py:18:        mm = nc.tensor.matmul(kit.ps[6 + b][:, 0:384], m["pn"][:, b], m["vde"][:, b], start=True, stop=True)
src/mamba/ssd.py:21:    v.tensor_tensor(heads(m["t1"]), heads(kit.ps[6][:, 0:384]), wide(m["ec"][:, 1]), ALU.mult).then_inc(s.dve)
src/mamba/ssd.py:25:    nc.scalar.copy(m["H"][:, 0], kit.ps[6][:, 0:384]).then_inc(s.act)
src/mamba/ssd.py:77:    ps = kit.psb(TURNED[i])
src/mamba/prenorm.py:63:        mm = nc.tensor.matmul(kit.ps[6][:, 128 * b : 128 * b + 128], lhs, m["identf"], start=True, stop=True)
src/mamba/prenorm.py:66:    nc.scalar.copy(m["rbc"], kit.ps[6][:, 0:384]).then_inc(s.act)
src/pythia/norm.py:11:    params.turn(kit, m["prows"][0:104], kit.psb(bank)[:, 0:104]).then_inc(s.pe)
src/pythia/norm.py:13:    nc.vector.tensor_copy(m["pp"][:, 0:104], kit.psb(bank)[:, 0:104]).then_inc(s.dve)
src/pythia/norm.py:42:    rows = kit.ps[4][:, 0:64].rearrange("p (i k) -> p i k", i=2)
src/pythia/final.py:25:    v.tensor_copy(m["orow"][:, 0:1024], kit.psb(6)[0:24]).then_inc(s.dve)
src/pythia/attn.py:7:    halves = ((kit.ps[5], 0, 512), (kit.ps[6][:, 0:256], 512, 768))
src/pythia/attn.py:30:    nc.scalar.copy(m["qkvp"][:, 2], kit.ps[6][:, 0:256]).then_inc(s.act)
src/pythia/attn.py:35:    flat, ps = m["qkvp"].rearrange("p k e -> p (k e)"), kit.ps[4][:, 0:192]
src/pythia/attn.py:58:        mm = pe.matmul(kit.ps[6][0:32, 256:257], m["prod"][:, e], m["onesf"][:, 0:1], start=e == 0, stop=e == 1)
src/pythia/attn.py:67:    nc.tensor.transpose(kit.ps[6][0:32, 0:128], m["s32"], m["identf"]).then_inc(s.pe)
src/pythia/attn.py:69:    v.tensor_copy(m["sall"][:, 0:128], kit.ps[6][0:32, 0:128]).then_inc(s.dve)
src/pythia/attn.py:70:    v.tensor_copy(m["sall"][:, 128:129], kit.ps[6][0:32, 256:257]).then_inc(s.dve)
src/pythia/attn.py:89:    pt, new = kit.ps[6][:, 288:320], kit.ps[6][:, 320:352]
src/pythia/ffn.py:3:BANKS = (1, 2, 3, 7)
src/pythia/ffn.py:37:    for k, bank in enumerate(BANKS):
src/pythia/ffn.py:56:    for k, bank in enumerate(BANKS):
src/pythia/ffn.py:64:        mm = pe.matmul(kit.ps[4][:, 32 * c : 32 * c + 32], m["dsb"][:, 128 * c : 128 * c + 128], m["sel4b"], start=True, stop=True)
src/pythia/ffn.py:67:    nc.vector.tensor_copy(m["part"], kit.ps[4].rearrange("p (c t) -> p c t", c=16)[:, :, FIRST:]).then_inc(s.dve)
src/pythia/cache.py:9:        ps = kit.psb(banks[i % 2])
src/schedule.py:37:    return cache.turn(kit, n, range(3, 6), (2, 6))
src/unet/intake.py:9:    main, rem = kit.psb(5)[:, 0:512], kit.psb(6)[0:32, 0:512]
src/unet/attn.py:33:            ps = kit.ps[6 + b // 2][:, 256 * (b % 2) : 256 * (b % 2) + 256]
src/unet/attn.py:63:        pe.transpose(kit.psb(4 + b % 2)[:, 512:640], m["mixn"][:, b], m["identb"]).then_inc(s.pe)
(53 lines in all)
~~~

The listing shows bank 4 used in attention by combine (attn.py line 35) and later by attended (ffn.py line 64), while bank 6 serves scores, turn and weighted. Does moving the transposes of chunk 2 to bank 4 cure the conflict in the check?

The message names PE WRITE(bank6) at src/pythia/attn.py line 58 against the earlier DVE READ(bank6) at src/mamba/ssd.py line 84, event 318 while the tensor engine is synchronized through 317. The change moved chunk 2 into src/pythia/block.py line 12, between combine and scores, and scores waits only for combined, a count from before the chunk. Chunk 2 transposes into TURNED[2] = 6, which the vector engine then scales into ys; scores writes column 256 of the same bank, quadrant 0, without a wait on those reads. In bank 4, chunk 2's tensor work first waits n.dve, past combine's reads; the next writer of bank 4, attended, waits for mixed, a later vector event.

~~~diff
--- a/src/mamba/ssd.py
+++ b/src/mamba/ssd.py
@@ -4,7 +4,7 @@
 from src.mamba import proj
 from src.mamba.config import GO, ORDER
 LANE = {2: 3, 0: 4, 1: 2}
-INSIDE, BEFORE, DECAY, TURNED = (0, 5, 0), (3, None, 3), (None, (1, 2), (1, 2)), (4, 4, 6)
+INSIDE, BEFORE, DECAY, TURNED = (0, 5, 0), (3, None, 3), (None, (1, 2), (1, 2)), (4, 4, 4)
 def wide(col):
     return col.unsqueeze(2).to_broadcast([128, 6, 64])
 def heads(ap):
~~~

The bank 6 conflict should disappear, because chunk 2 and scores no longer share a bank, and bank 4 is ordered on both sides by vector waits. The kernel likely passes; scores keeps its early start. A further fault hidden behind this first message remains possible.

~~~text
tile_stack_unet_mamba780_pythia1b.py: 36 modules, 1820 lines
Relative error of output 0 in the simulator: 3.719e-03
Relative error of output 1 in the simulator: 5.310e-03
Relative error of output 2 in the simulator: 6.141e-03
1 passed
~~~

## Why

The change put chunk 2 between combine and scores in src/pythia/block.py. Chunk 2 transposed yb into bank 6, and the vector engine read that bank into ys at src/mamba/ssd.py line 84. Scores wrote column 256 of bank 6 at src/pythia/attn.py line 58, waiting for combined, a count taken before chunk 2. The first run raised PsumBankConflict: the read was DVE instruction 318, while PE was synchronized with DVE through 317. Changing only TURNED[2] from 6 to 4 gave a pass, which bears the mechanism out.

In these runs, the next tensor write to the bank that chunk 2's ys reads used failed where its wait stopped short of those reads, and held where a vector wait past them came first.

Read before the verdict: src/unet/plan.py:1-41, src/mamba/proj.py:1-80, src/mamba/proj.py:158-199, src/mamba/ssd.py:1-80, src/pythia/attn.py:1-80, src/mamba/ssd.py:80-89, src/unet/output.py:1-47.
